# Will this change to a Trainium2 kernel pass its check?

The kernel runs 3 model parts in a row (qwen306, citri, f5) on the 8 cores of one Trainium2 chip. It is written with Tile and Bass and kept as a source tree under src/, which a build step joins into one file. The check builds it, runs it in the instruction-level simulator with the race detector on, and compares the outputs with a reference. The source before the change passes.

## The change

~~~diff
--- a/src/qwen306/attn.py
+++ b/src/qwen306/attn.py
@@ -14,11 +14,13 @@
     top = stat[:, N_MAX + h : N_MAX + h + 1]
     softmax.row_max(nc, top, ps[:, :end])
     nc.vector.tensor_scalar(k.sb("q.diag", j % 2)[:, h, :], k.consts.ident[:], top, None, ALU.mult)
+def next_bank(k):
+    k.turn_st += 1
+    return B_ST[k.turn_st % len(B_ST)]
 def weigh(k, j, g):
     nc, qkt, pt = k.nc, k.sb("q.qkt"), k.sb("q.pt", j % 2)
     n = min(2, j + 1 - g)
-    ps = k.bank(B_ST[(k.turn_st) % len(B_ST)], [P, n, HEADS, P], F32, "st")
-    k.turn_st += 1
+    ps = k.bank(next_bank(k), [P, n, HEADS, P], F32, "st")
     for i in range(n):
         key = g + i
         nc.tensor.matmul(ps[:, i], lhsT=qkt[:, 2, key * P : (key + 1) * P], rhs=qkt[:, 0:2, j * P : (j + 1) * P], start=True, stop=False)
--- a/src/qwen306/boot.py
+++ b/src/qwen306/boot.py
@@ -12,11 +12,12 @@
     for n, _, _ in WEIGHTS:
         w = k.sb(f"q.w{n}")
         burst(k, f"w{n}", [(w, w[:], k.ins[f"qwen306_w_{n}"][:, :].rearrange("(p k) c -> p k c", k=KT))])
+def load_gains(k):
+    rows = k.sb("q.rows")
+    burst(k, "gains", [(rows, rows[:, at : at + size], k.ins[f"qwen306_{n}"][:].unsqueeze(0)) for n, at, size in GAINS], k.nc.scalar)
 def load_tables(k):
-    raw, rows = k.sb("q.raw"), k.sb("q.rows")
-    moves = [(rows, rows[:, at : at + size], k.ins[f"qwen306_{n}"][:].unsqueeze(0)) for n, at, size in GAINS]
-    moves += [(raw, raw[:, i, :, :], k.ins[f"qwen306_{n}"][:, :].rearrange("(p r) c -> p r c", p=P)) for i, n in enumerate(("cos", "sin"))]
-    burst(k, "tables", moves)
+    raw = k.sb("q.raw")
+    burst(k, "tables", [(raw, raw[:, i, :, :], k.ins[f"qwen306_{n}"][:, :].rearrange("(p r) c -> p r c", p=P)) for i, n in enumerate(("cos", "sin"))])
 def load_own(k, pid):
     nc, x, own = k.nc, k.ins["qwen306_x"], k.sb("q.own")
     nc.sync.dma_start(own[:LEN_B, :], x[bass.ds(pid * LEN_B + FIRST_B, LEN_B), :])
--- a/src/qwen306/pipeline.py
+++ b/src/qwen306/pipeline.py
@@ -2,49 +2,53 @@
 from src.common.types import ENG
 from src.qwen306 import attn, boot, proj, qkv
 from src.qwen306.config import B_EARLY, B_GRAM, B_QKV, B_TURN, B_XT, HEADS, TILES
-AHEAD = 4
+AHEAD = 3
 def prologue(k):
     warm.hold(k, B_TURN, 6)
+    qkv.turn_x(k, 0, B_XT[0])
+    qkv.row_scale(k, 0, B_GRAM)
+    warm.hold(k, B_TURN, 8)
+    boot.spread_gains(k)
+    boot.fold_gain(k)
+    qkv.scale_rows(k, 0, qkv.project(k, 0, B_EARLY[0]))
+    qkv.turn_x(k, 1, B_XT[1])
+    qkv.row_scale(k, 1, B_GRAM)
+    boot.turn_rows(k)
+    ps = qkv.project(k, 1, B_EARLY[2])
+    boot.turn_columns(k)
+    qkv.scale_rows(k, 1, ps)
+    qkv.turn_x(k, 2, B_XT[2])
+    qkv.row_scale(k, 2, B_GRAM)
+    qkv.turn_x(k, 3, B_XT[0])
+    qkv.scale_rows(k, 2, qkv.project(k, 2, B_EARLY[0]))
+    qkv.row_scale(k, 3, B_GRAM)
+    qkv.turn_x(k, 4, B_XT[1])
     for j in range(2):
-        qkv.turn_x(k, j, B_XT[j])
-        qkv.row_scale(k, j, B_GRAM)
-    boot.spread_gains(k)
-    boot.turn_rows(k)
-    boot.fold_gain(k)
-    for j in range(AHEAD):
-        ps = qkv.project(k, j, B_EARLY[0])
-        if j == 0:
-            boot.turn_columns(k)
-        qkv.scale_rows(k, j, ps)
-        qkv.turn_x(k, j + 2, B_XT[j % 3])
-        if j + 2 <= AHEAD:
-            qkv.row_scale(k, j + 2, B_GRAM)
-        if j >= 2:
-            qkv.rope(k, j - 2)
-            qkv.turn_qk(k, j - 2)
+        qkv.rope(k, j)
+        qkv.turn_qk(k, j)
     for h in range(HEADS):
         attn.scores(k, 0, h)
 def step(k, j):
-    ahead = j + 1 < TILES
-    if ahead:
+    groups = list(range(0, j + 1, 2))
+    if j + 1 < TILES:
         attn.scores(k, j + 1, 0)
-    if j + 2 < TILES:
-        qkv.rope(k, j + 2)
-    groups = list(range(0, j + 1, 2))
     for g in groups[:2]:
         attn.weigh(k, j, g)
-    if ahead:
+    if j + 1 < TILES:
         attn.scores(k, j + 1, 1)
     for g in groups[2:]:
         attn.weigh(k, j, g)
+    if j:
+        attn.turn_mix(k, j - 1)
+    ps = qkv.project(k, j + AHEAD, B_QKV) if j + AHEAD < TILES else None
     if j + 2 < TILES:
+        qkv.rope(k, j + 2)
         qkv.turn_qk(k, j + 2)
+    if ps:
+        qkv.scale_rows(k, j + AHEAD, ps)
     attn.mix(k, j)
-    if j + AHEAD < TILES:
-        qkv.scale_rows(k, j + AHEAD, qkv.project(k, j + AHEAD, B_QKV))
-    attn.turn_mix(k, j)
     if j + AHEAD + 1 < TILES:
-        qkv.row_scale(k, j + AHEAD + 1, B_QKV)
+        qkv.row_scale(k, j + AHEAD + 1, attn.next_bank(k))
     if j + AHEAD + 2 < TILES:
         qkv.turn_x(k, j + AHEAD + 2, B_TURN)
 def run(k):
--- a/src/schedule.py
+++ b/src/schedule.py
@@ -62,10 +62,11 @@
     with k.tc.manual_schedule(engines={ENG.SP, ENG.Pool, ENG.DVE}):
         warm.start(k)
         k.consts = consts.Consts(k)
+        q_boot.load_gains(k)
         q_boot.load_x(k, range(1))
+        q_boot.load_weights(k)
+        q_boot.load_x(k, range(1, 2))
         q_boot.load_tables(k)
-        q_boot.load_x(k, range(1, 2))
-        q_boot.load_weights(k)
         q_boot.load_x(k, range(2, q_config.TILES))
         for j in range(q_config.TILES):
             k.nc.gpsimd.memset(k.sb("q.qkv", j)[:, 512:513], 1.0)
~~~

## Review

The change moves the gains into their own load, reorders the prologue and step of src/qwen306/pipeline.py, and picks PSUM banks through next_bank. What does the whole of that file hold before the change, including the end of step and run?

~~~text
$ cat -n src/qwen306/pipeline.py | sed -n '1,80p'
1	from src.common import warm
2	from src.common.types import ENG
3	from src.qwen306 import attn, boot, proj, qkv
4	from src.qwen306.config import B_EARLY, B_GRAM, B_QKV, B_TURN, B_XT, HEADS, TILES
5	AHEAD = 4
6	def prologue(k):
7	    warm.hold(k, B_TURN, 6)
8	    for j in range(2):
9	        qkv.turn_x(k, j, B_XT[j])
10	        qkv.row_scale(k, j, B_GRAM)
11	    boot.spread_gains(k)
12	    boot.turn_rows(k)
13	    boot.fold_gain(k)
14	    for j in range(AHEAD):
15	        ps = qkv.project(k, j, B_EARLY[0])
16	        if j == 0:
17	            boot.turn_columns(k)
18	        qkv.scale_rows(k, j, ps)
19	        qkv.turn_x(k, j + 2, B_XT[j % 3])
20	        if j + 2 <= AHEAD:
21	            qkv.row_scale(k, j + 2, B_GRAM)
22	        if j >= 2:
23	            qkv.rope(k, j - 2)
24	            qkv.turn_qk(k, j - 2)
25	    for h in range(HEADS):
26	        attn.scores(k, 0, h)
27	def step(k, j):
28	    ahead = j + 1 < TILES
29	    if ahead:
30	        attn.scores(k, j + 1, 0)
31	    if j + 2 < TILES:
32	        qkv.rope(k, j + 2)
33	    groups = list(range(0, j + 1, 2))
34	    for g in groups[:2]:
35	        attn.weigh(k, j, g)
36	    if ahead:
37	        attn.scores(k, j + 1, 1)
38	    for g in groups[2:]:
39	        attn.weigh(k, j, g)
40	    if j + 2 < TILES:
41	        qkv.turn_qk(k, j + 2)
42	    attn.mix(k, j)
43	    if j + AHEAD < TILES:
44	        qkv.scale_rows(k, j + AHEAD, qkv.project(k, j + AHEAD, B_QKV))
45	    attn.turn_mix(k, j)
46	    if j + AHEAD + 1 < TILES:
47	        qkv.row_scale(k, j + AHEAD + 1, B_QKV)
48	    if j + AHEAD + 2 < TILES:
49	        qkv.turn_x(k, j + AHEAD + 2, B_TURN)
50	def run(k):
51	    k.turn_st = 0
52	    with k.tc.manual_schedule(engines={ENG.PE, ENG.Activation, ENG.DVE, ENG.Pool}):
53	        prologue(k)
54	    x = proj.open_exchange(k)
55	    with k.tc.manual_schedule(engines={ENG.PE, ENG.Activation, ENG.DVE}):
56	        for j in range(TILES):
57	            step(k, j)
58	            if j == 2:
59	                proj.send_early(k, x)
60	    proj.send_late(k, x)
61	    warm.hold(k, B_QKV, 14)
62	    x.close()
~~~

The file shows turn_mix(k, j) inside step and send_early after step 2; the change calls turn_mix(k, j - 1) and adds no call after the last step in the lines shown. Which tiles and banks do scores, weigh, mix and turn_mix use in src/qwen306/attn.py?

~~~text
$ cat -n src/qwen306/attn.py | sed -n '1,80p'
1	from src.common import softmax
2	from src.common.types import ACT, ALU, F32, P
3	from src.qwen306.config import B_PV, B_S, B_ST, B_TURN, HEAD, HEADS
4	N_MAX, N_INV = 8, 10
5	def scores(k, j, h):
6	    nc, qkt, stat, end = k.nc, k.sb("q.qkt"), k.sb("q.stat", j), (j + 1) * P
7	    one = end <= 512
8	    ps = k.bank(B_S + h if one else B_S, [P, 512 if one else 1024], F32, "s")
9	    query = qkt[:, h, j * P : end]
10	    for c in range(0, end, 512):
11	        e = min(end, c + 512)
12	        nc.tensor.matmul(ps[:, c:e], lhsT=query, rhs=qkt[:, 2, c:e], start=True, stop=e < end)
13	    nc.tensor.matmul(ps[:, j * P : end], lhsT=k.consts.ident[:], rhs=k.consts.causal[:], start=False, stop=True)
14	    top = stat[:, N_MAX + h : N_MAX + h + 1]
15	    softmax.row_max(nc, top, ps[:, :end])
16	    nc.vector.tensor_scalar(k.sb("q.diag", j % 2)[:, h, :], k.consts.ident[:], top, None, ALU.mult)
17	def weigh(k, j, g):
18	    nc, qkt, pt = k.nc, k.sb("q.qkt"), k.sb("q.pt", j % 2)
19	    n = min(2, j + 1 - g)
20	    ps = k.bank(B_ST[(k.turn_st) % len(B_ST)], [P, n, HEADS, P], F32, "st")
21	    k.turn_st += 1
22	    for i in range(n):
23	        key = g + i
24	        nc.tensor.matmul(ps[:, i], lhsT=qkt[:, 2, key * P : (key + 1) * P], rhs=qkt[:, 0:2, j * P : (j + 1) * P], start=True, stop=False)
25	        if key == j:
26	            nc.tensor.matmul(ps[:, i], lhsT=k.consts.ident[:], rhs=k.consts.causal_t[:], start=False, stop=False)
27	        nc.tensor.matmul(ps[:, i], lhsT=k.consts.ones[:], rhs=k.sb("q.diag", j % 2)[:], start=False, stop=True)
28	    nc.scalar.activation(pt[:, g : g + n], ps[:], ACT.Exp)
29	def mix(k, j):
30	    nc, pt, stat, out = k.nc, k.sb("q.pt", j % 2), k.sb("q.stat", j), k.sb("q.mixrow", j % 2)
31	    ps = k.bank(B_PV, [P, HEADS, HEAD + 1], F32, "pv")
32	    for h in range(HEADS):
33	        for i in range(j + 1):
34	            nc.tensor.matmul(ps[:, h, :], lhsT=pt[:, i, h, :], rhs=k.sb("q.qkv", i)[:, 384:513], start=i == 0, stop=i == j)
35	    inv = stat[:, N_INV : N_INV + HEADS]
36	    nc.vector.reciprocal(inv, ps[:, :, HEAD])
37	    for h in range(HEADS):
38	        nc.scalar.activation(out[:, h, :], ps[:, h, :HEAD], ACT.Copy, scale=inv[:, h : h + 1])
39	def turn_mix(k, j):
40	    nc, row = k.nc, k.sb("q.mixrow", j % 2)
41	    ps = k.bank(B_TURN, [P, HEADS, P], k.sb("q.mixrow").dtype, "mixt")
42	    for h in range(HEADS):
43	        nc.tensor.transpose(ps[:, h, :], row[:, h, :], k.consts.ident[:])
44	    nc.vector.tensor_copy(k.sb("q.mix")[:, :, j * P : (j + 1) * P], ps[:])
~~~

Does src/qwen306/proj.py call turn_mix itself, and which tiles do send_early and send_late read?

~~~text
$ cat -n src/qwen306/proj.py | sed -n '1,80p'
1	from src.common.exchange import Exchange
2	from src.common.matmul import accumulate, flip
3	from src.common.norms import inv_sqrt, mean_square
4	from src.common.types import ALU, F32, P
5	from src.qwen306.config import B_H2, B_PROJ, EPS, FIRST_B, KT, LEN_B, WIDTH
6	WORD = "R p h (S t) -> S p (R h) t"
7	def open_exchange(k):
8	    every = k.sb("q.mixall")
9	    return Exchange(k, "mix", [every[:, :, LEN_B:], every[:, :, :LEN_B]])
10	def send_early(k, x):
11	    x.send(k.sb("q.mix")[:, :, :FIRST_B], scatter=WORD)
12	def send_late(k, x):
13	    x.send(k.sb("q.mix")[:, :, FIRST_B:], scatter=WORD)
14	def project(k):
15	    nc, every, x1 = k.nc, k.sb("q.mixall"), k.sb("q.x1")
16	    ps = k.bank(B_PROJ, [P, WIDTH], F32, "wo")
17	    for n in range(2):
18	        col = slice(512 * n, 512 * n + 512)
19	        accumulate(nc, ps[:, col], [(every[:, c, :], k.stream.take(f"q.wo{c // 4}")[:, c % 4, col]) for c in range(16)])
20	        nc.vector.tensor_tensor(x1[:, col], ps[:, col], k.sb("q.own")[:, col], ALU.add)
21	    for i in range(4):
22	        k.stream.done(f"q.wo{i}")
23	def norm(k):
24	    nc, x1, h2, stat = k.nc, k.sb("q.x1"), k.sb("q.h2"), k.sb("q.stat2")
25	    mean_square(nc, stat[:, 0:1], x1[:], WIDTH, k.sb("q.waste")[:])
26	    inv_sqrt(k, stat[:, 1:2], stat[:, 0:1], EPS)
27	    nc.vector.tensor_scalar(h2[:], x1[:], stat[:, 1:2], None, ALU.mult)
28	    ps = flip(k, B_H2, [h2[:, i * P : (i + 1) * P] for i in range(KT)], P, "h2t")
29	    for i in range(KT):
30	        nc.vector.tensor_scalar(k.sb("q.h2t")[:, i, :], ps[:, i, :], k.vec.col("qwen306_g_m", i), None, ALU.mult)
~~~

The answer is no: in src/qwen306/proj.py lines 10 to 13 only send slices of q.mix split at FIRST_B. What are FIRST_B, TILES and the bank numbers in src/qwen306/config.py?

~~~text
$ cat -n src/qwen306/config.py | sed -n '1,80p'
1	NAME = "qwen306"
2	TOKENS, WIDTH, HIDDEN = 1024, 1024, 3072
3	HEADS, HEAD = 2, 128
4	TILES, KT = TOKENS // 128, WIDTH // 128
5	FIRST_B, LEN_B, LEN_A = 384, 80, 48
6	SCALE, EPS = 0.088388348, 1e-6
7	COLS = ("core_a", "core_b", "hbm")
8	SHARDS = {"qwen306_w_q": (None, COLS), "qwen306_w_k": (None, COLS), "qwen306_w_v": (None, COLS)}
9	B_S, B_ST, B_PV, B_QKV, B_TURN = 0, (2, 3, 4), 5, 6, 7
10	B_XT, B_EARLY, B_GRAM = (2, 3, 4), (6, 0, 1), 5
11	B_PROJ, B_H2, B_GATE, B_UP, B_HID, B_DOWN = 6, 4, (0, 2), (1, 3), (4, 5), 6
12	VECTORS = [("qwen306_g_m", 8)]
~~~

The lines of src/qwen306/attn.py show turn_mix as the writer of q.mix at line 44. Which lines of src/ name turn_mix, turn_st, next_bank, q.mix or AHEAD, so that the last tile and the early send can be judged?

~~~text
$ grep -rnE 'turn_mix|turn_st|next_bank|"q\.mix|AHEAD' src
src/qwen306/proj.py:8:    every = k.sb("q.mixall")
src/qwen306/proj.py:11:    x.send(k.sb("q.mix")[:, :, :FIRST_B], scatter=WORD)
src/qwen306/proj.py:13:    x.send(k.sb("q.mix")[:, :, FIRST_B:], scatter=WORD)
src/qwen306/proj.py:15:    nc, every, x1 = k.nc, k.sb("q.mixall"), k.sb("q.x1")
src/qwen306/attn.py:20:    ps = k.bank(B_ST[(k.turn_st) % len(B_ST)], [P, n, HEADS, P], F32, "st")
src/qwen306/attn.py:21:    k.turn_st += 1
src/qwen306/attn.py:30:    nc, pt, stat, out = k.nc, k.sb("q.pt", j % 2), k.sb("q.stat", j), k.sb("q.mixrow", j % 2)
src/qwen306/attn.py:39:def turn_mix(k, j):
src/qwen306/attn.py:40:    nc, row = k.nc, k.sb("q.mixrow", j % 2)
src/qwen306/attn.py:41:    ps = k.bank(B_TURN, [P, HEADS, P], k.sb("q.mixrow").dtype, "mixt")
src/qwen306/attn.py:44:    nc.vector.tensor_copy(k.sb("q.mix")[:, :, j * P : (j + 1) * P], ps[:])
src/qwen306/plan.py:25:    p.add("q.mixrow", [P, HEADS, HEAD], BF16, b, z, copies=2)
src/qwen306/plan.py:26:    p.add("q.mix", [P, HEADS, TOKENS], BF16, b, z)
src/qwen306/plan.py:27:    p.add("q.mixall", [P, 16, P], BF16, b, "q_proj")
src/qwen306/pipeline.py:5:AHEAD = 4
src/qwen306/pipeline.py:14:    for j in range(AHEAD):
src/qwen306/pipeline.py:20:        if j + 2 <= AHEAD:
src/qwen306/pipeline.py:43:    if j + AHEAD < TILES:
src/qwen306/pipeline.py:44:        qkv.scale_rows(k, j + AHEAD, qkv.project(k, j + AHEAD, B_QKV))
src/qwen306/pipeline.py:45:    attn.turn_mix(k, j)
src/qwen306/pipeline.py:46:    if j + AHEAD + 1 < TILES:
src/qwen306/pipeline.py:47:        qkv.row_scale(k, j + AHEAD + 1, B_QKV)
src/qwen306/pipeline.py:48:    if j + AHEAD + 2 < TILES:
src/qwen306/pipeline.py:49:        qkv.turn_x(k, j + AHEAD + 2, B_TURN)
src/qwen306/pipeline.py:51:    k.turn_st = 0
~~~

Which banks, tiles and engines do turn_x, row_scale, project, scale_rows, rope and turn_qk use in src/qwen306/qkv.py?

~~~text
$ cat -n src/qwen306/qkv.py | sed -n '1,80p'
1	from src.common.matmul import accumulate, flip
2	from src.common.norms import inv_sqrt, mean_square
3	from src.common.types import ACT, ALU, F32, P
4	from src.qwen306.config import B_TURN, EPS, HEAD, KT, WIDTH
5	S_MS, S_R, H_MS, H_R = 0, 1, 2, 5
6	def row_scale(k, j, bank):
7	    nc, stat, xt = k.nc, k.sb("q.stat", j), k.sb("q.xt", j)
8	    ps = k.bank(bank, [P, P], F32, "gram")
9	    accumulate(nc, ps[:], [(xt[:, i, :], xt[:, i, :]) for i in range(KT)])
10	    square = stat[:, S_MS : S_MS + 1]
11	    nc.vector.scalar_tensor_tensor(k.sb("q.waste")[:, :P], ps[:], 1.0 / WIDTH, k.consts.ident[:], ALU.mult, ALU.mult, accum_out=square)
12	    inv_sqrt(k, stat[:, S_R : S_R + 1], square, EPS)
13	def turn_x(k, j, bank):
14	    x = k.sb("q.x", j)[:].rearrange("t (p i) -> t i p", i=KT)
15	    ps = flip(k, bank, [x[:, i, :] for i in range(KT)], P, "xt")
16	    k.nc.vector.tensor_copy(k.sb("q.xt", j)[:], ps[:])
17	def project(k, j, bank):
18	    xt, w = k.sb("q.xt", j), k.sb("q.wqkv")
19	    ps = k.bank(bank, [P, 512], F32, "qkv")
20	    accumulate(k.nc, ps[:], [(xt[:, i, :], w[:, i, :]) for i in range(KT)])
21	    return ps
22	def scale_rows(k, j, ps):
23	    stat, qkv = k.sb("q.stat", j), k.sb("q.qkv", j)
24	    k.nc.scalar.activation(qkv[:, :512], ps[:], ACT.Copy, scale=stat[:, S_R : S_R + 1])
25	    for h in range(3):
26	        mean_square(k.nc, stat[:, H_MS + h : H_MS + h + 1], qkv[:, h * HEAD : (h + 1) * HEAD], HEAD, k.sb("q.waste")[:, :HEAD])
27	    inv_sqrt(k, stat[:, H_R : H_R + 3], stat[:, H_MS : H_MS + 3], EPS)
28	def rope(k, j):
29	    nc, stat, qkv, gain, trig = k.nc, k.sb("q.stat", j), k.sb("q.qkv", j), k.sb("q.gain"), k.sb("q.trig")
30	    work, out = k.sb("q.rope", j % 2), k.sb("q.roped", j % 2)
31	    for h in range(3):
32	        part = slice(h * HEAD, (h + 1) * HEAD)
33	        nc.vector.scalar_tensor_tensor(work[:, 0, part], qkv[:, part], stat[:, H_R + h : H_R + h + 1], gain[:, h, :], ALU.mult, ALU.mult)
34	    halves = lambda ap: ap.rearrange("p (h s c) -> p h s c", h=3, s=2)
35	    src, straight, cross, turned = (halves(ap) for ap in (work[:, 0, :], work[:, 1, :], work[:, 2, :], out[:]))
36	    cos, sin = (trig[:, j, i, :].unsqueeze(1).to_broadcast([P, 3, 64]) for i in range(2))
37	    for s, op in ((0, ALU.subtract), (1, ALU.add)):
38	        nc.vector.tensor_tensor(straight[:, :, s, :], src[:, :, s, :], cos, ALU.mult)
39	        nc.vector.tensor_tensor(cross[:, :, s, :], src[:, :, 1 - s, :], sin, ALU.mult)
40	        nc.vector.tensor_tensor(turned[:, :, s, :], straight[:, :, s, :], cross[:, :, s, :], op)
41	def turn_qk(k, j):
42	    out = k.sb("q.roped", j % 2)
43	    ps = flip(k, B_TURN, [out[:, h * HEAD : (h + 1) * HEAD] for h in range(3)], P, "qkt")
44	    k.nc.scalar.activation(k.sb("q.qkt")[:, :, j * P : (j + 1) * P], ps[:], ACT.Copy)
~~~

What order do the loads, run and the later phases take in src/schedule.py?

~~~text
$ cat -n src/schedule.py | sed -n '1,80p'
1	from src.citri import config as c_config
2	from src.citri import conv as c_conv
3	from src.citri import entry as c_entry
4	from src.citri import mlp as c_mlp
5	from src.citri import out as c_out
6	from src.citri import plan as c_plan
7	from src.citri import squeeze as c_squeeze
8	from src.common import consts, stream, vectors, warm
9	from src.common.arena import Arena, Plan
10	from src.common.ctx import Ctx
11	from src.common.types import ENG
12	from src.f5 import attn as f_attn
13	from src.f5 import config as f_config
14	from src.f5 import entry as f_entry
15	from src.f5 import ffn as f_ffn
16	from src.f5 import mod as f_mod
17	from src.f5 import out as f_out
18	from src.f5 import plan as f_plan
19	from src.f5 import proj as f_proj
20	from src.f5 import qkv as f_qkv
21	from src.f5 import rows as f_rows
22	from src.qwen306 import boot as q_boot
23	from src.qwen306 import config as q_config
24	from src.qwen306 import ffn as q_ffn
25	from src.qwen306 import out as q_out
26	from src.qwen306 import pipeline as q_pipeline
27	from src.qwen306 import plan as q_plan
28	from src.qwen306 import proj as q_proj
29	STAGES = ("q_boot", "q_attn", "q_proj", "q_ffn", "c_0", "c_1", "f_in", "f_attn", "f_proj", "f_ffn", "f_out")
30	def make_sheets():
31	    one, two = vectors.Sheet("one", "q_proj"), vectors.Sheet("two", "q_ffn")
32	    for v, n in q_config.VECTORS:
33	        one.add(v, n)
34	    for b, sheet in enumerate((one, two)):
35	        for what, n in c_config.VECTORS:
36	            sheet.add(c_config.name(what, b), n)
37	    for v, n in f_config.VECTORS:
38	        two.add(v, n)
39	    return [one, two]
40	def make_plan(sheets):
41	    p = Plan(STAGES)
42	    first, last = STAGES[0], STAGES[-1]
43	    consts.plan(p, first, last)
44	    vectors.plan(p, sheets, "q_proj", last)
45	    stream.plan(p, first, "q_proj", last)
46	    warm.plan(p, first, last)
47	    q_plan.buffers(p)
48	    c_plan.buffers(p)
49	    f_plan.buffers(p)
50	    p.pack()
51	    return p
52	def run(tc, ins, outs):
53	    k = Ctx(tc, ins, outs)
54	    k.sheets = sheets = make_sheets()
55	    with tc.sbuf_pool(name="arena", bufs=1) as sbuf, tc.psum_pool(name="banks", bufs=1) as psum:
56	        k.arena = Arena(make_plan(sheets), sbuf, psum)
57	        k.vec = vectors.Vectors(k, sheets)
58	        k.stream = stream.Stream(k, q_plan.loads() + f_plan.mod_loads() + c_plan.loads() + f_plan.loads())
59	        boot(k)
60	        f5(k, citri(k, qwen(k)))
61	def boot(k):
62	    with k.tc.manual_schedule(engines={ENG.SP, ENG.Pool, ENG.DVE}):
63	        warm.start(k)
64	        k.consts = consts.Consts(k)
65	        q_boot.load_x(k, range(1))
66	        q_boot.load_tables(k)
67	        q_boot.load_x(k, range(1, 2))
68	        q_boot.load_weights(k)
69	        q_boot.load_x(k, range(2, q_config.TILES))
70	        for j in range(q_config.TILES):
71	            k.nc.gpsimd.memset(k.sb("q.qkv", j)[:, 512:513], 1.0)
72	        k.stream.fill(stream.SLOTS)
73	        k.pid_sync = k.nc.sync.partition_id()
74	        q_boot.load_own(k, k.pid_sync)
75	        k.pid_vector = k.nc.vector.partition_id()
76	def qwen(k):
77	    q_pipeline.run(k)
78	    for s in k.sheets:
79	        k.vec.clear(s)
80	        stream.burst(k, s.name, k.vec.moves(s))
~~~

src/qwen306/config.py sets FIRST_B 384 and TILES 8, and the grep shows one call of turn_mix; the changed step reaches tile 7 nowhere, and tile 2 after send_early. The hazards are q.mix unwritten at both sends, shared banks and stores, and load order. Which tiles and copies does src/qwen306/plan.py place?

~~~text
$ cat -n src/qwen306/plan.py | sed -n '1,70p'
1	from src.common.stream import Load
2	from src.common.types import BF16, F32, P
3	from src.qwen306.config import HEAD, HEADS, KT, TILES, TOKENS, WIDTH
4	def buffers(p):
5	    a, b, z = "q_boot", "q_attn", "q_attn"
6	    p.add("q.x", [P, WIDTH], BF16, a, z, copies=TILES)
7	    p.add("q.xt", [P, KT, P], BF16, a, z, copies=TILES)
8	    p.add("q.wqkv", [P, KT, 512], BF16, a, z)
9	    for n, cols in (("q", 256), ("k", 128), ("v", 128)):
10	        p.add(f"q.w{n}", [P, KT, cols], BF16, a)
11	    p.add("q.rows", [1, 1280], BF16, a)
12	    p.add("q.ga", [P, KT], F32, a)
13	    p.add("q.raw", [P, 2, 8, 64], BF16, a)
14	    p.add("q.flat", [P, TOKENS], BF16, a)
15	    p.add("q.trig", [P, TILES, 2, 64], BF16, a, z)
16	    p.add("q.gain", [P, 3, HEAD], BF16, a, z)
17	    p.add("q.stat", [P, 16], F32, a, z, copies=TILES)
18	    p.add("q.waste", [P, WIDTH], BF16, a, "q_proj")
19	    p.add("q.qkv", [P, 528], BF16, a, z, copies=TILES)
20	    p.add("q.rope", [P, 3, 384], BF16, a, z, copies=2)
21	    p.add("q.roped", [P, 384], BF16, a, z, copies=2)
22	    p.add("q.qkt", [P, 3, TOKENS], BF16, b, z)
23	    p.add("q.diag", [P, HEADS, P], BF16, b, z, copies=2)
24	    p.add("q.pt", [P, TILES, HEADS, P], BF16, b, z, copies=2)
25	    p.add("q.mixrow", [P, HEADS, HEAD], BF16, b, z, copies=2)
26	    p.add("q.mix", [P, HEADS, TOKENS], BF16, b, z)
27	    p.add("q.mixall", [P, 16, P], BF16, b, "q_proj")
28	    p.add("q.own", [P, WIDTH], BF16, a, "q_proj")
29	    p.add("q.x1", [P, WIDTH], F32, "q_proj", "q_ffn")
30	    p.add("q.stat2", [P, 4], F32, "q_proj")
31	    p.add("q.h2", [P, WIDTH], BF16, "q_proj")
32	    p.add("q.h2t", [P, KT, P], BF16, "q_proj", "q_ffn")
33	    p.add("q.act", [P, 512], BF16, "q_ffn", copies=2)
34	    p.add("q.hid", [P, 512], BF16, "q_ffn", copies=2)
35	    p.add("q.hidt", [P, 24, P], BF16, "q_ffn")
36	    p.add("q.y0", [P, WIDTH], BF16, "q_ffn", "c_0")
37	    p.add("q.y0all", [P, 8, WIDTH], BF16, "q_ffn", "c_1")
38	def loads():
39	    out = [Load(f"q.wo{i}", "qwen306_w_o", (512 * i, 512 * i + 512), (0, WIDTH)) for i in range(4)]
40	    for j in range(3):
41	        for w in ("gate", "up"):
42	            out += [Load(f"q.{w}{j}{half}", f"qwen306_w_{w}", (512 * half, 512 * half + 512), (1024 * j, 1024 * j + 1024)) for half in range(2)]
43	    out += [Load(f"q.down{i}", "qwen306_w_down", (512 * i, 512 * i + 512), (0, WIDTH)) for i in range(6)]
44	    return out
~~~

Memory is packed by Arena and Plan, whose code has not been shown. Do tiles in src/common/arena.py share bytes, and are they cleared before use?

~~~text
$ cat -n src/common/arena.py | sed -n '1,80p'
1	from src.common.types import BANK, P, row_bytes
2	ALIGN = 32
3	SBUF_LIMIT = 207 * 1024
4	class Buffer:
5	    def __init__(self, name, shape, dtype, first, last, copies):
6	        self.name, self.shape, self.dtype = name, list(shape), dtype
7	        self.first, self.last, self.copies = first, last, copies
8	        self.each = -(-row_bytes(shape, dtype) // ALIGN) * ALIGN
9	        self.offset = None
10	    @property
11	    def total(self):
12	        return self.each * self.copies
13	class Plan:
14	    def __init__(self, stages):
15	        self.stages = {s: i for i, s in enumerate(stages)}
16	        self.buffers = {}
17	    def add(self, name, shape, dtype, first, last=None, copies=1):
18	        assert name not in self.buffers, name
19	        a, b = self.stages[first], self.stages[last or first]
20	        assert a <= b, (name, first, last)
21	        self.buffers[name] = Buffer(name, shape, dtype, a, b, copies)
22	    def pack(self):
23	        items = list(self.buffers.values())
24	        span = lambda b: b.last - b.first
25	        orders = [
26	            lambda b: (-span(b), b.first, -b.total),
27	            lambda b: (-b.total, b.first),
28	            lambda b: (-b.total * (span(b) + 1), b.first),
29	            lambda b: (b.first, -span(b), -b.total),
30	        ]
31	        best = min((self.fit(sorted(items, key=o)) for o in orders), key=lambda m: m[0])
32	        assert best[0] <= SBUF_LIMIT, f"{best[0]} bytes of a partition; live at once: {self.floor()}"
33	        for b in items:
34	            b.offset = best[1][b.name]
35	        return best[0]
36	    def fit(self, items):
37	        at, placed = {}, []
38	        for b in items:
39	            live = sorted((at[o.name], at[o.name] + o.total) for o in placed if o.first <= b.last and b.first <= o.last)
40	            pos = 0
41	            for lo, hi in live:
42	                if pos + b.total <= lo:
43	                    break
44	                pos = max(pos, hi)
45	            at[b.name] = pos
46	            placed.append(b)
47	        return max(at[b.name] + b.total for b in items), at
48	    def floor(self):
49	        return {s: sum(b.total for b in self.buffers.values() if b.first <= i <= b.last) for s, i in self.stages.items()}
50	class Arena:
51	    def __init__(self, plan, sbuf, psum):
52	        self.plan, self.sbuf, self.psum = plan, sbuf, psum
53	        self.live, self.count = {}, 0
54	    def tile(self, name, copy=0):
55	        if (name, copy) not in self.live:
56	            self.live[name, copy] = self.fresh(name, copy)
57	        return self.live[name, copy]
58	    def fresh(self, name, copy=0, shape=None, dtype=None):
59	        b = self.plan.buffers[name]
60	        self.count += 1
61	        shape, dtype = list(shape or b.shape), dtype or b.dtype
62	        assert row_bytes(shape, dtype) <= b.each, name
63	        label = f"{name}_{copy}_{self.count}".replace(".", "_")
64	        return self.sbuf.tile(shape, dtype, name=label, tag=label, offset=b.offset + (copy % b.copies) * b.each)
65	    def bank(self, first, shape, dtype, name):
66	        self.count += 1
67	        label = f"{name}_{self.count}".replace(".", "_")
68	        assert first * BANK + row_bytes(shape, dtype) <= 8 * BANK and shape[0] <= P, label
69	        return self.psum.tile(list(shape), dtype, name=label, tag=label, offset=first * BANK)
~~~

arena.py lays q.mix without clearing it. Which library lines raise on a read of a tile that no instruction wrote?

~~~text
$ grep -rnE 'without (a |any )?(prior |previous )?writ|no (prior|previous|earlier) writ|read.{0,30}(has no|no) writ|before any write|unwritten (tile|bytes|region|read)' lib/concourse
(library or docs, not printed)
~~~

The search pointed to lib/concourse/bass_interp_rust.pyi line 462, which says that by default unwritten bytes, or another tensor's, raise on a read. What do the lines around it say of when the check of reads is on and what it raises?

~~~text
$ cat -n lib/concourse/bass_interp_rust.pyi | sed -n '445,475p'
(library or docs, not printed)
~~~

Read checks raise on unwritten or another tensor's bytes unless switched off (bass_interp_rust.pyi lines 461 to 463). Does the changed kernel read the unwritten columns of q.mix, and is that what the check reports?

## Verdict

1. The change reorders boot and prologue, sets AHEAD to 3, and has step j call turn_mix(j - 1) in place of turn_mix(j). run is unchanged.
2. turn_mix (attn.py 44) is the one writer of q.mix that the grep shows. Before, steps 0 to 2 wrote columns 0 to 383 ahead of send_early, and step 7 wrote 896 to 1023 ahead of send_late.
3. Now send_early, after step 2, finds 0 to 255 written and reads 0 to 383 (FIRST_B 384). Tile 2 is written in step 3. Step 7 writes tile 6; nothing writes tile 7, yet send_late reads it.
4. arena.py does not clear tiles. The simulator's stub (lines 461 to 463) says that a read of unwritten bytes, or of another tensor's, raises by default. No line read turns that off.
5. Banks: project holds 6 while turn_qk takes 7 and weigh takes 2 to 4; row_scale takes a bank of that ring. The index moves on before each use, so the order is still a rotation. Banks are Tile tiles, so sharing is likely ordered.
6. q.x, q.xt, q.stat and q.qkv have eight copies. Step j projects j + 3, whose xt and scale come earlier.
7. Gains go on the scalar queue; its scheduling was not read and stays open. The unwritten read weighs most.

Forecast: bad read.

## The check

~~~text
tile_stack_qwen306_citri_f5.py: 41 modules, 1386 lines
E   concourse.bass_interp.WorkerFailure: Worker process crashed during simulation: 5 (exit code 1)
E   Worker 5 raised RuntimeError: Attempt to read data for sbuf tensor q_mix_0_104_671 (id: 76) accessed memory that's partially uninitialized [len(self.mem_ids) = 205]
E   caused by RuntimeError: in instruction I-823: OpDebugInfo(OpDebugInfoData { op_name: None, tensorizer_id: None, filename: Some("tile_stack_qwen306_citri_f5.py"), lineno: Some(233), bass_funcname: Some("common_exchange__Exchange.send"), kernel_name: Some("test_tile_stack_qwen306_citri_f5:timed_kernel"), 
1 failed
~~~

## Finding the cause

The check confirmed a bad read. Does a patch that moves the early send past step 3 and turns the last tile after the loop make both sends read only written columns?

The message names q_mix_0, read by Exchange.send in instruction I-823 on worker 5, as partially uninitialized. In the changed step of src/qwen306/pipeline.py the call is attn.turn_mix(k, j - 1), under if j, while run still calls proj.send_early after step 2 and proj.send_late after step 7. turn_mix (src/qwen306/attn.py 46) writes 128 columns per tile. By the end of step 2 tiles 0 and 1 have been turned, so columns 0 to 255 are written, but send_early reads up to FIRST_B, 384. Tile 2 is written in step 3. Step 7 turns tile 6, and no call turns tile 7, so send_late also would read columns 896 to 1023 unwritten. The deferred turn lacks a matching shift of the early send and a last turn after the loop.

~~~diff
--- a/src/qwen306/pipeline.py
+++ b/src/qwen306/pipeline.py
@@ -59,8 +59,9 @@
     with k.tc.manual_schedule(engines={ENG.PE, ENG.Activation, ENG.DVE}):
         for j in range(TILES):
             step(k, j)
-            if j == 2:
+            if j == 3:
                 proj.send_early(k, x)
+        attn.turn_mix(k, TILES - 1)
     proj.send_late(k, x)
     warm.hold(k, B_QKV, 14)
     x.close()
~~~

The check likely passes: the early send now follows the turn of tile 2 in step 3, and tile 7 is turned before the late send. The scalar-queue gains load and the reordered prologue have been built and run as far as the send, but the later steps are unproven.

~~~text
tile_stack_qwen306_citri_f5.py: 41 modules, 1387 lines
Relative error of output 0 in the simulator: 3.323e-03
Relative error of output 1 in the simulator: 3.894e-03
Relative error of output 2 in the simulator: 4.718e-03
1 passed
~~~

The fix was run again with one part left out at a time (lines of the changed kernel):
- src/qwen306/pipeline.py:62: needed; without it: E   concourse.bass_interp.WorkerFailure: Worker process crashed during simulation: 6 (exit code 1)
- src/qwen306/pipeline.py:64: needed; without it: E   concourse.bass_interp.WorkerFailure: Worker process crashed during simulation: 1 (exit code 1), 3 (exit code 1), 8 (exit code 1)

## Why

In src/qwen306/pipeline.py the changed step calls attn.turn_mix(k, j - 1), while run still calls proj.send_early after step 2. By then columns 0 to 255 of q.mix are written, but the send takes columns 0 to 383, since FIRST_B is 384. Tile 7 is never turned, although send_late takes columns up to 1023. The run stopped in Exchange.send with q_mix_0 partially uninitialized. That message does not say which send it was. Moving the early send after step 3 and adding attn.turn_mix(k, TILES - 1) after the loop passed, and leaving out either part crashed workers again. In these runs, the versions that passed had turned every tile in a send's column range of q.mix earlier in the program than that send, and the changed kernel, which had not, failed.

Read before the verdict: src/qwen306/pipeline.py:1-80, src/qwen306/attn.py:1-80, src/qwen306/proj.py:1-80, src/qwen306/config.py:1-80, src/qwen306/qkv.py:1-80, src/schedule.py:1-80, src/qwen306/plan.py:1-70, src/common/arena.py:1-80, lib/concourse/bass_interp_rust.pyi:445-475.
